# Will this change to a Trainium2 kernel pass its check?

The kernel runs 3 model parts in a row (whispe, codegen350, persimmon) on the 8 cores of one Trainium2 chip. It is written with Tile and Bass and kept as a source tree under src/, which a build step joins into one file. The check builds it, runs it in the instruction-level simulator with the race detector on, and compares the outputs with a reference. The source before the change passes.

## The change

~~~diff
--- a/src/codegen350/qkv.py
+++ b/src/codegen350/qkv.py
@@ -3,7 +3,7 @@
 from src.common.ffn import scale_block
 from src.common.landing import hidden
 from src.common.types import PARTS, SLICE
-def project(k, bank):
+def project(k, bank, beside):
     nc, h, raw = k.nc, hidden(k, "e.h0", 64), k.take("c.raw")
     k.take("c.turn")
     ps = [k.banks.f32(f"c_{x}", bank + i) for i, x in enumerate("qkv")]
@@ -11,6 +11,7 @@
         k.live["c.arrived"] = scale_block(k, h, kb, k["c.ga"], k["c.ba"])
         for i, x in enumerate("qkv"):
             nc.tensor.matmul(ps[i][:, 0, :], lhsT=k[f"c.w{x}"][:, kb, :], rhs=h[:, :, kb, :], start=kb == 0, stop=kb == 7)
+    beside()
     for i, x in enumerate("qkv"):
         own = raw[:, i, :].rearrange("p (j s t) -> p s j t", s=8, t=SLICE)
         got = ps[i][:, 0, :].rearrange("p (s j t) -> p s j t", s=8, t=SLICE)
--- a/src/common/finish.py
+++ b/src/common/finish.py
@@ -4,16 +4,22 @@
 ROW = 2048
 def send_partial(k, got, part, after=None):
     k.exchange.scatter(got, part, "R (S t) c -> S (R t) c", after)
-def reduce_rows(k, pair, parts, rows, bias, residuals, at=0):
-    nc, sel, last = k.nc, k.consts.select, len(parts) - 1
-    halves = [(slice(512 * n, 512 * (n + 1)), ps[rows, 0, :]) for n, ps in enumerate(pair)]
-    for wide, out in halves:
+def begin_sums(k, pair, rows, bias, residuals, at=0):
+    for n, ps in enumerate(pair):
+        wide, out = slice(512 * n, 512 * (n + 1)), ps[rows, 0, :]
         add_row(k, out, bias, slice(at + wide.start, at + wide.stop), start=True, stop=False)
         for one in residuals:
-            nc.tensor.matmul(out, lhsT=k.consts.ident[:, rows], rhs=one[:, wide], start=False, stop=False)
+            k.nc.tensor.matmul(out, lhsT=k.consts.ident[:, rows], rhs=one[:, wide], start=False, stop=False)
+def end_sums(k, pair, parts, rows):
     for i, (j, got) in enumerate(parts):
-        for wide, out in halves:
-            nc.tensor.matmul(out, lhsT=sel[:, j, rows], rhs=got[:, wide], start=False, stop=i == last)
+        for n, ps in enumerate(pair):
+            k.nc.tensor.matmul(
+                ps[rows, 0, :], lhsT=k.consts.select[:, j, rows], rhs=got[:, 512 * n : 512 * (n + 1)],
+                start=False, stop=i == len(parts) - 1,
+            )
+def reduce_rows(k, pair, parts, rows, bias, residuals, at=0):
+    begin_sums(k, pair, rows, bias, residuals, at)
+    end_sums(k, pair, parts, rows)
 def collect(k, box, rows, after=None):
     k.exchange.gather(box[:, :, :], rows, "R p c -> S R p c", after)
 def copy_rows(k, out, pair, rows):
--- a/src/schedule.py
+++ b/src/schedule.py
@@ -83,6 +83,8 @@
     lead.step(16)
     lead.store()
     lead.step(8)
+    k.take("p.scaled")
+    p_fold.weights(k, (0,), alone=True)
     w_out.send(k, w.TRAIL, turn_trail, "e.h1", "w.hl1", shared=False)
     lead.run()
     k.stream.run_behind(p_plan.DOWN_LOADS[:2], k["w.arrived0"])
@@ -90,26 +92,26 @@
     w_down.run(k, LEAD, PLAN["w.down"])
     for j in LEAD:
         w_down.send(k, j)
-    trail.step(32)
-    k.take("p.scaled")
-    p_fold.weights(k, range(2, 6))
-    trail.store()
     k.nc.scalar.preload_act_table_set(EXP_SET)
     k.take_rows("w.y", w.LEAD.stop)
-    w_hand.total(k, w.LEAD, LEAD, PLAN["w.total"][0])
+    w_hand.begin(k, w.LEAD, PLAN["w.total"][0])
+    trail.step(24)
+    p_fold.weights(k, range(2, 6))
+    w_hand.end(k, w.LEAD, LEAD)
     c_norm.norm(k)
+    trail.step(8)
+    c_norm.send(k, PLAN["c.turn"])
+    fold.step(8)
+    trail.store()
     w_down.run(k, TRAIL, PLAN["w.down_trail"])
-    c_norm.send(k, PLAN["c.turn"])
+    k.nc.scalar.preload_act_table_set(EXP_SET)
 def second_layer(k):
     fold = k.fold
-    p_fold.weights(k, (6, 7, 0))
     w_hand.store(k, w.LEAD)
     c_attend.prepare(k)
     k.take_rows("c.y", 0)
-    fold.step(8)
     add_constant = fold.turn()
-    warm(k, PLAN["w.warm"], 12)
-    c_qkv.project(k, PLAN["c.project"])
+    c_qkv.project(k, PLAN["c.project"], lambda: p_fold.weights(k, (6, 7)))
     k.stream.run_behind(p_plan.DOWN_LOADS[2:], k["c.arrived"])
     for j in TRAIL:
         w_down.send(k, j, k["c.arrived"])
@@ -136,7 +138,8 @@
     c_down.send(k, 3)
     c_attend.weights(k, 0, nothing)
     c_attend.values(k, 0)
-    w_hand.total(k, w.TRAIL, TRAIL, PLAN["w.total"][1])
+    w_hand.begin(k, w.TRAIL, PLAN["w.total"][1])
+    w_hand.end(k, w.TRAIL, TRAIL)
     c_hand.total(k, c.LEAD, C_LEAD, PLAN["c.total"][0])
     return add_constant
 def third_layer(k, add_constant):
--- a/src/whispe/hand_over.py
+++ b/src/whispe/hand_over.py
@@ -1,13 +1,14 @@
-from src.common.finish import collect, copy_rows, reduce_rows
+from src.common.finish import begin_sums, collect, copy_rows, end_sums
 from src.common.finish import store as store_rows
 from src.common.landing import partial
 from src.common.params import row
 def load(k, group):
     row(k, "w.bdn", k.ins["whispe_b_down"], group)
-def total(k, rows, tiles, bank):
+def begin(k, rows, bank):
     k.live[f"w.total{rows.start}"] = pair = k.banks.pair("w_sum", bank)
-    parts = [(j, partial(k, "e.got", 1024 * j, 1024)) for j in tiles]
-    reduce_rows(k, pair, parts, rows, "w.bdn", (k["w.hi"], k["w.lo"]))
+    begin_sums(k, pair, rows, "w.bdn", (k["w.hi"], k["w.lo"]))
+def end(k, rows, tiles):
+    end_sums(k, k[f"w.total{rows.start}"], [(j, partial(k, "e.got", 1024 * j, 1024)) for j in tiles], rows)
 def store(k, rows):
     copy_rows(k, k["w.y"], k[f"w.total{rows.start}"], rows)
 def to_rank0(k, rows, after=None):
~~~

## Review

The change moves the w_hand partial sums, p_fold.weights calls and c_norm.send in the first two layers of src/schedule.py. What is the order of calls before these edits?

~~~text
$ cat -n src/schedule.py | sed -n '1,80p'
1	from src.codegen350 import attend as c_attend
2	from src.codegen350 import config as c
3	from src.codegen350 import down as c_down
4	from src.codegen350 import ffn_up as c_up
5	from src.codegen350 import hand_over as c_hand
6	from src.codegen350 import norm_in as c_norm
7	from src.codegen350 import plan as c_plan
8	from src.codegen350 import qkv as c_qkv
9	from src.codegen350 import rotary as c_rotary
10	from src.common import landing
11	from src.common.banks import PLAN
12	from src.common.norms import EXP_SET
13	from src.common.transpose import warm
14	from src.persimmon import down as p_down
15	from src.persimmon import ffn_up as p_up
16	from src.persimmon import finish as p_finish
17	from src.persimmon import fold as p_fold
18	from src.persimmon import norm_in as p_norm
19	from src.persimmon import plan as p_plan
20	from src.whispe import attend as w_attend
21	from src.whispe import config as w
22	from src.whispe import ffn_down as w_down
23	from src.whispe import ffn_up as w_up
24	from src.whispe import hand_over as w_hand
25	from src.whispe import norm_in as w_norm
26	from src.whispe import out_proj as w_out
27	from src.whispe import plan as w_plan
28	from src.whispe import qkv as w_qkv
29	STAGES = (
30	    "start", "w.norm", "w.qkv", "w.attend", "w.out", "w.up", "w.down", "w.hand", "c.norm", "w.late", "c.qkv", 
31	    "c.attend", "c.up", "c.down", "w.last", "c.hand", "p.norm", "c.late", "p.up", "p.down", "p.finish", "end",
32	)
33	LEAD, TRAIL = range(4), range(4, 6)
34	C_LEAD, C_TRAIL = range(2, 4), range(2)
35	def shards():
36	    return {**w_plan.SHARDS, **c_plan.SHARDS, **p_plan.SHARDS}
37	def buffers(tables):
38	    weights = [*w_plan.WEIGHTS, *c_plan.WEIGHTS, *p_plan.WEIGHTS]
39	    return [*tables, *landing.BUFFERS, *weights, *w_plan.WORK, *c_plan.WORK, *p_plan.WORK]
40	def load(k):
41	    group = []
42	    w_norm.load(k)
43	    for one in (w_qkv.load, w_out.load, w_hand.load, c_norm.load, c_hand.load, p_finish.load):
44	        one(k, group)
45	    k.nc.scalar.preload_act_table_set(EXP_SET)
46	    k.stream.run(w_plan.LOADS[:3])
47	    k.stream.small(k.nc.sync, group)
48	    k.stream.run(w_plan.LOADS[3:] + c_plan.LOADS)
49	    for one in (w_up.load, c_up.load, p_up.load):
50	        one(k)
51	    w_attend.prepare(k)
52	    k.take_rows("w.xl", w.MINE)
53	    k.consts.late()
54	def nothing():
55	    pass
56	def run(k):
57	    w_norm.run(k, w_qkv.Projections(k).step)
58	    k.stream.run(p_plan.UP_LOADS)
59	    k.local_rows(k["w.xl"], k.ins["whispe_x"], w.TILES)
60	    c_rotary.load(k)
61	    p_norm.load(k)
62	    w_attend.run(k)
63	    k.consts.selectors()
64	    c_rotary.tables(k)
65	    p_norm.widen(k)
66	    w_out.prepare(k)
67	    k.fold = p_fold.Fold(k, PLAN["p.row"])
68	    warm(k, PLAN["w.warm"], 3)
69	    k.fold.step(4)
70	    first_feed_forward(k)
71	    third_layer(k, second_layer(k))
72	def first_feed_forward(k):
73	    fold, (out_lead, out_trail), (turn_lead, turn_trail) = k.fold, PLAN["w.out"], PLAN["w.turn2"]
74	    w_out.project(k, w.LEAD, out_lead)
75	    fold.step(10)
76	    w_out.measure(k, w.LEAD)
77	    w_out.send(k, w.LEAD, turn_lead, "e.h0", "w.hl0")
78	    w_out.keep(k, w.LEAD)
79	    w_out.project(k, w.TRAIL, out_trail)
80	    fold.step(10)
~~~

What do the later lines of the file call, and in what order, before and after the moved calls?

~~~text
$ cat -n src/schedule.py | sed -n '81,160p'
81	    w_out.measure(k, w.TRAIL)
82	    lead, trail = (w_up.start(k, *x) for x in ((w.LEAD, "e.h0", PLAN["w.up"][0], 2), (w.TRAIL, "e.h1", PLAN["w.up"][1], 4)))
83	    lead.step(16)
84	    lead.store()
85	    lead.step(8)
86	    w_out.send(k, w.TRAIL, turn_trail, "e.h1", "w.hl1", shared=False)
87	    lead.run()
88	    k.stream.run_behind(p_plan.DOWN_LOADS[:2], k["w.arrived0"])
89	    w_out.keep(k, w.TRAIL)
90	    w_down.run(k, LEAD, PLAN["w.down"])
91	    for j in LEAD:
92	        w_down.send(k, j)
93	    trail.step(32)
94	    k.take("p.scaled")
95	    p_fold.weights(k, range(2, 6))
96	    trail.store()
97	    k.nc.scalar.preload_act_table_set(EXP_SET)
98	    k.take_rows("w.y", w.LEAD.stop)
99	    w_hand.total(k, w.LEAD, LEAD, PLAN["w.total"][0])
100	    c_norm.norm(k)
101	    w_down.run(k, TRAIL, PLAN["w.down_trail"])
102	    c_norm.send(k, PLAN["c.turn"])
103	def second_layer(k):
104	    fold = k.fold
105	    p_fold.weights(k, (6, 7, 0))
106	    w_hand.store(k, w.LEAD)
107	    c_attend.prepare(k)
108	    k.take_rows("c.y", 0)
109	    fold.step(8)
110	    add_constant = fold.turn()
111	    warm(k, PLAN["w.warm"], 12)
112	    c_qkv.project(k, PLAN["c.project"])
113	    k.stream.run_behind(p_plan.DOWN_LOADS[2:], k["c.arrived"])
114	    for j in TRAIL:
115	        w_down.send(k, j, k["c.arrived"])
116	    w_hand.to_rank0(k, w.LEAD)
117	    w_hand.to_output(k, w.LEAD, LEAD)
118	    lead, trail = (c_up.start(k, rows, bank) for rows, bank in zip((c.LEAD, c.TRAIL), PLAN["c.up"]))
119	    lead.step(4)
120	    c_qkv.turns(k, PLAN["c.swap"], lambda: lead.step(10))
121	    c_qkv.values(k, PLAN["c.values"])
122	    c_attend.maxima(k, 1, lambda: lead.step(4))
123	    c_attend.max_row(k, 1, nothing)
124	    c_attend.weights(k, 1, lambda: trail.step(3))
125	    c_attend.values(k, 1)
126	    trail.step(32)
127	    lead.store()
128	    trail.store()
129	    k.nc.scalar.preload_act_table_set(EXP_SET)
130	    c_attend.maxima(k, 0, nothing)
131	    c_down.run(k, 2)
132	    c_down.send(k, 2)
133	    c_attend.max_row(k, 0, nothing)
134	    p_fold.weights(k, (1,), alone=True)
135	    c_down.run(k, 3)
136	    c_down.send(k, 3)
137	    c_attend.weights(k, 0, nothing)
138	    c_attend.values(k, 0)
139	    w_hand.total(k, w.TRAIL, TRAIL, PLAN["w.total"][1])
140	    c_hand.total(k, c.LEAD, C_LEAD, PLAN["c.total"][0])
141	    return add_constant
142	def third_layer(k, add_constant):
143	    p_norm.norm(k)
144	    w_hand.store(k, w.TRAIL)
145	    c_down.run(k, 0)
146	    p_norm.send(k, PLAN["p.turn"])
147	    c_hand.store(k, c.LEAD)
148	    c_down.run(k, 1)
149	    add_constant()
150	    p_up.run(k)
151	    for j in C_TRAIL:
152	        c_down.send(k, j, k["p.arrived"])
153	    c_hand.to_rank0(k, c.LEAD, k["p.arrived"])
154	    w_hand.to_rank0(k, w.TRAIL, k["p.arrived"])
155	    w_hand.to_output(k, w.TRAIL, TRAIL)
156	    c_hand.to_output(k, c.LEAD, C_LEAD)
157	    p_down.run(k, range(2))
158	    c_hand.total(k, c.TRAIL, C_TRAIL, PLAN["c.total"][1])
159	    c_hand.store(k, c.TRAIL)
160	    c_hand.to_rank0(k, c.TRAIL)
~~~

PLAN is imported from src/common/banks.py. Which banks belong to w.total, w.up, w.down_trail, c.turn, p.row and the others?

~~~text
$ cat -n src/common/banks.py | sed -n '1,80p'
1	from src.common.types import BF16, F32, PARTS
2	BANK = 2048
3	WIDE = 512
4	PLAN = {
5	    "w.turn": (4, 5, 6, 7), "w.k": 0, "w.q": 2, "w.v": (6, 7),
6	    "w.attend": {"s": (0, 2), "st": (4, 5), "av": 6, "row": 7},
7	    "w.angle": 6, "w.warm": 5, "p.row": 6,
8	    "w.out": (2, 0), "w.turn2": (4, 2),
9	    "w.up": (2, 2), "w.down": (2, 4, 0, 2), "w.total": (0, 0), "w.down_trail": (2, 4),
10	    "c.turn": 2, "c.project": 3, "c.swap": 3, "c.values": 5,
11	    "c.up": (0, 2), "c.attend": {"s": (4, 5), "st": (4, 5), "av": 6, "row": 6},
12	    "c.down": (4, 6, 0, 2), "c.total": (2, 6),
13	    "p.turn": 4, "p.up": 0, "p.down": (4, 6, 0, 2), "p.total": (4, 6),
14	}
15	class Banks:
16	    def __init__(self, pool):
17	        self.pool = pool
18	    def f32(self, name, bank, count=1, parts=PARTS):
19	        assert 0 <= bank and bank + count <= 8
20	        return self.pool.tile([parts, count, WIDE], F32, offset=bank * BANK, name=name)
21	    def pair(self, name, bank):
22	        return [self.f32(f"{name}{n}", bank + n) for n in range(2)]
23	    def bf16(self, name, bank, shape):
24	        return self.pool.tile(list(shape), BF16, offset=bank * BANK, name=name)
~~~

The change calls p_fold.weights with (0,) and alone=True early, and with (6, 7) from inside the projection. What does that function read and write, and what does Fold.step use?

~~~text
$ cat -n src/persimmon/fold.py | sed -n '1,80p'
1	from src.common.types import ACT, ALU, F32, PARTS
2	BLOCKS, HALVES = 8, 2
3	def block(k, half, fb):
4	    return k[f"p.wup{2 * half + fb // 4}"][:, fb % 4, :]
5	class Fold:
6	    def __init__(self, k, bank):
7	        self.k, self.row = k, k.banks.pair("p_row", bank)
8	        self.products = self._products()
9	    def _products(self):
10	        k, last = self.k, HALVES * BLOCKS - 1
11	        for i in range(last + 1):
12	            half, fb = divmod(i, BLOCKS)
13	            for n, ps in enumerate(self.row):
14	                k.nc.tensor.matmul(
15	                    ps[:1, 0, :], lhsT=k["p.bm"][:, half, fb : fb + 1], rhs=block(k, half, fb)[:, 512 * n : 512 * (n + 1)],
16	                    start=i == 0, stop=i == last,
17	                )
18	                yield
19	    def step(self, count):
20	        for _ in range(count):
21	            next(self.products, None)
22	    def turn(self):
23	        k, nc, row = self.k, self.k.nc, self.k.take("p.row")
24	        for n, ps in enumerate(self.row):
25	            nc.scalar.copy(out=row[:, 512 * n : 512 * (n + 1)], in_=ps[:1, 0, :])
26	        column, k.live["p.bias"] = (k.small.tile([PARTS, BLOCKS], F32, name=f"p_{x}", bufs=1) for x in ("column", "bias"))
27	        box = nc.dram_tensor("p_constant", [PARTS * BLOCKS], F32)
28	        nc.sync.dma_start(out=box[:].rearrange("(o n) -> o n", o=1), in_=row[:, :])
29	        with nc.allow_non_contiguous_dma(reason="small vector"):
30	            nc.sync.dma_start(out=column[:], in_=box[:].rearrange("(m p) -> p m", p=PARTS))
31	        return lambda: nc.vector.tensor_tensor(out=k["p.bias"][:], in0=column[:], in1=k["p.bup"][:], op=ALU.add)
32	def weights(k, blocks, alone=False):
33	    for fb in blocks:
34	        _weights(k, fb, alone)
35	def _weights(k, fb, alone):
36	    one, two, part = block(k, 0, fb), block(k, 1, fb), k["p.scaled"]
37	    gains = [k["p.gm32"][:, half, fb : fb + 1] for half in range(HALVES)]
38	    if alone:
39	        k.nc.vector.tensor_scalar(out=part[:, fb % 2, :], in0=two, scalar1=gains[1], scalar2=None, op0=ALU.mult)
40	    else:
41	        k.nc.scalar.activation(out=part[:, fb % 2, :], in_=two, func=ACT.Copy, scale=gains[1])
42	    k.nc.vector.scalar_tensor_tensor(out=one, in0=one, scalar=gains[0], in1=part[:, fb % 2, :], op0=ALU.mult, op1=ALU.add)
~~~

src/common/banks.py places a tile at bank times 2048 bytes, and PLAN gives w.total (0, 0) and w.up (2, 2). src/persimmon/fold.py lines 36 to 42 rewrite half 0 of p.wup in place. How does the pipeline of step, store and run take its banks?

~~~text
$ cat -n src/common/ffn.py | sed -n '1,44p'
1	from src.common.types import ALU, PARTS, SLICE
2	def scale_block(k, h, kb, gain, bias):
3	    at = h[:, :, kb, :]
4	    return k.nc.vector.tensor_scalar(
5	        out=at, in0=at, scalar1=gain[:, kb : kb + 1], scalar2=bias[:, kb : kb + 1], op0=ALU.mult, op1=ALU.add
6	    )
7	class Up:
8	    def __init__(self, k, name, h, w, hid, bank, group, emit, before=None):
9	        self.k, self.name, self.h, self.w, self.hid = k, name, h, w, hid
10	        self.bank, self.group, self.emit, self.before = bank, group, emit, before
11	        self.ready, self.products = [], self._products()
12	    def _products(self):
13	        k, h, n, group = self.k, self.h, 8 * self.h.shape[3], self.group
14	        per = 512 // n
15	        blocks = h.shape[2]
16	        for first in range(0, len(self.hid), group):
17	            ps = [k.banks.f32(f"{self.name}{i}", self.bank + first // per + i) for i in range(group // per)]
18	            at = [ps[i // per][:, 0, n * (i % per) : n * (i % per + 1)] for i in range(group)]
19	            order = [(kb, i) for kb in range(blocks) for i in range(group)]
20	            if first:
21	                order = [(kb, i) for i in range(group) for kb in range(blocks)]
22	            for kb, i in order:
23	                if self.before and first == 0 and i == 0:
24	                    self.before(kb)
25	                m = first + i
26	                k.nc.tensor.matmul(
27	                    at[i], lhsT=self.w[:, kb, PARTS * m : PARTS * (m + 1)], rhs=h[:, :, kb, :],
28	                    start=kb == 0 and i % per == 0, stop=kb == blocks - 1, skip_group_check=per > 1,
29	                )
30	                if kb == blocks - 1 and i % per == per - 1:
31	                    self.ready += [(m - d, at[i - d]) for d in reversed(range(per))]
32	                yield
33	    def step(self, count):
34	        for _ in range(count):
35	            next(self.products, None)
36	    def store(self):
37	        split = "p (s j t) -> p s j t"
38	        while self.ready:
39	            m, pre = self.ready.pop(0)
40	            self.emit(m, self.hid[m].rearrange("p (j s t) -> p s j t", s=8, t=SLICE), pre.rearrange(split, s=8, t=SLICE))
41	    def run(self):
42	        for _ in self.products:
43	            self.store()
44	        self.store()
~~~

The change splits trail.step(32) into 24 and 8 around w_hand.end and c_norm.norm. What does src/whispe/ffn_up.py start, and which activation function does it use?

~~~text
$ cat -n src/whispe/ffn_up.py | sed -n '1,16p'
1	from src.common.ffn import Up, scale_block
2	from src.common.landing import hidden
3	from src.common.params import tall_columns
4	from src.common.types import ACT
5	from src.whispe.config import HIDDEN
6	def load(k):
7	    tall_columns(k, "w.bup", k.ins["whispe_b_up"], HIDDEN // 128)
8	def start(k, rows, landing, bank, group):
9	    h = hidden(k, landing, rows.stop - rows.start)
10	    def emit(m, out, pre):
11	        k.nc.scalar.activation(out=out, in_=pre, func=ACT.Gelu_apprx_tanh, bias=k["w.bup"][:, m : m + 1])
12	    def before(kb):
13	        k.live[f"w.arrived{rows.start}"] = scale_block(k, h, kb, k["w.gm"], k["w.bm"])
14	    tiles = [k.live.get(f"w.hid{m}") or k.take(f"w.hid{m}") for m in range(HIDDEN // 128)]
15	    positions = [t[:, 8 * rows.start : 8 * rows.stop] for t in tiles]
16	    return Up(k, "w_up", h, k["w.wup"], positions, bank, group, emit, before)
~~~

src/common/ffn.py lines 36 to 40 read PSUM only in store, and the changed order puts trail.store behind c_norm.send, whose bank PLAN gives as 2, the bank of w.up. What does src/codegen350/norm_in.py place there and in what order?

~~~text
$ cat -n src/codegen350/norm_in.py | sed -n '1,13p'
1	from src.codegen350.config import MINE
2	from src.common.landing import hidden
3	from src.common.norms import RowNorm
4	from src.common.params import columns
5	from src.common.transpose import BLOCKS, turn_rows
6	def load(k, group):
7	    columns(k, "c.ga", k.ins["codegen350_g_a"], BLOCKS, group)
8	    columns(k, "c.ba", k.ins["codegen350_b_a"], BLOCKS, group)
9	def norm(k):
10	    RowNorm(k, k["w.total0"], MINE).write(k.take("c.z"))
11	def send(k, bank):
12	    own, to = k.take("c.hl"), hidden(k, "e.h0", 64)
13	    turn_rows(k, "c_turn", bank, own, k["c.z"], MINE, lambda half: k.exchange.gather_blocks(to, own[:], half))
~~~

src/common/ffn.py line 17 forms banks from the width of h, which comes from hidden. What is its shape in src/common/landing.py, and how large are e.h0 and e.h1?

~~~text
$ cat -n src/common/landing.py | sed -n '1,24p'
1	from src.common.arena import Buffer
2	from src.common.types import BF16
3	BUFFERS = [
4	    Buffer("e.mix", (128, 768), BF16, "start", "end"),
5	    Buffer("e.h0", (128, 4096), BF16, "start", "end"),
6	    Buffer("e.h1", (128, 2048), BF16, "start", "end"),
7	    Buffer("e.got", (128, 6144), BF16, "start", "end"),
8	]
9	BOXES = {
10	    "e.w0": (8, 64, 1024), "e.w64": (8, 32, 1024), "e.c32": (8, 32, 1024), "e.c0": (8, 32, 1024),
11	}
12	SENDS = 32
13	def allocate(k):
14	    for b in BUFFERS:
15	        k.take(b.name)
16	    for name, shape in BOXES.items():
17	        k.live[name] = k.nc.dram_tensor(name.replace(".", "_"), list(shape), BF16, addr_space="Shared")
18	    return [k[b.name][:] for b in BUFFERS] + [k[name][:, :, :] for name in BOXES]
19	def mixed(k, lo, hi):
20	    return k["e.mix"][:, 8 * lo : 8 * hi].rearrange("p (r c) -> p r c", r=8)
21	def hidden(k, name, rows):
22	    return k[name][:, : 64 * rows].rearrange("p (r b c) -> p r b c", r=8, b=8)
23	def partial(k, name, at, width):
24	    return k[name][:, at : at + width]
~~~

The turn tile of the send is in question. How does src/common/transpose.py take and size its PSUM tile?

~~~text
$ cat -n src/common/transpose.py | sed -n '1,21p'
1	BLOCKS = 8
2	def turn(k, out, z, rows, block):
3	    src = z[rows, :].rearrange("t (p k) -> t k p", k=BLOCKS)[:, block, :]
4	    k.nc.tensor.matmul(out, lhsT=src, rhs=k.consts.ident[rows, rows], start=True, stop=True)
5	def turn_rows(k, name, bank, out, z, rows, send, shared=True):
6	    n = rows.stop - rows.start
7	    for half in range(2):
8	        ps = k.banks.f32(name, bank + half)
9	        for i in range(BLOCKS // 2):
10	            turn(k, ps[:, 0, n * i : n * (i + 1)], z, rows, BLOCKS // 2 * half + i)
11	        at = slice(BLOCKS // 2 * half, BLOCKS // 2 * (half + 1))
12	        turned = ps[:, 0, : n * BLOCKS // 2].rearrange("p (b t) -> p b t", t=n)
13	        if half and shared:
14	            k.nc.scalar.copy(out=out[:, at, :], in_=turned)
15	        else:
16	            k.nc.vector.tensor_copy(out=out[:, at, :], in_=turned)
17	        send(half)
18	def warm(k, bank, count):
19	    ps = k.banks.f32("warm", bank)
20	    for _ in range(count):
21	        k.nc.tensor.matmul(ps[:, 0, :], lhsT=k.consts.ones[:, :128], rhs=k.consts.ones[:], start=True, stop=True)
~~~

The pool places each tile at a fixed offset, by src/common/banks.py lines 20 and 24. Where is the overlap of a new tile with an older one treated, and how is the older one released?

~~~text
$ grep -rnE 'release|overlap|offset=' docs
(library or docs, not printed)
~~~

docs/trainium-docs/programming-models/02-tile.md lines 48 to 61 treat tiles placed by hand. For h of 32 rows, src/common/ffn.py lines 13 to 17 give n = 8 x 32 = 256, per = 2 and banks 2 and 3, the two of c.turn. What happens to an access to the older tile after the newer one has been written?

~~~text
$ cat -n docs/trainium-docs/programming-models/02-tile.md | sed -n '28,80p'
(library or docs, not printed)
~~~

The Tile page says that a first write waits for the last use of earlier tiles on its bytes. Which pools, and which scheduler setting, does src/main.py open for PSUM?

~~~text
$ cat -n src/main.py | sed -n '1,33p'
1	from concourse import mybir
2	from src import schedule
3	from src.common import landing
4	from src.common.arena import Arena, Buffer
5	from src.common.banks import Banks
6	from src.common.consts import Consts
7	from src.common.exchange import Exchange, open_exchange
8	from src.common.kit import Kit
9	from src.common.params import ROWS_SHAPE
10	from src.common.pipeline import Pipeline
11	from src.common.stream import Stream
12	from src.common.types import BF16
13	ORDERED = {mybir.EngineType.PE, mybir.EngineType.Activation, mybir.EngineType.DVE, mybir.EngineType.Pool}
14	TABLES = [
15	    Buffer("k.ident", (128, 128), BF16, "start", "end"),
16	    Buffer("k.select", (128, 6, 96), BF16, "start", "end"),
17	    Buffer("k.swap", (128, 128), BF16, "start", "end"),
18	    Buffer("k.mask_q", (128, 128), BF16, "start", "end"),
19	    Buffer("k.mask_k", (128, 128), BF16, "start", "end"),
20	    Buffer("k.ones", (128, 512), BF16, "start", "end"),
21	    Buffer("k.rows", ROWS_SHAPE, BF16, "start", "end"),
22	]
23	def input_shard_spec():
24	    return schedule.shards()
25	def tile_stack_whispe_codegen350_persimmon_kernel(tc, ins, outs):
26	    with tc.sbuf_pool(name="arena", bufs=1) as sbuf, tc.sbuf_pool(name="small", bufs=2) as small, tc.psum_pool(name="banks", bufs=1) as psum:
27	        k = Kit(tc, tc.nc, ins, outs, Arena(sbuf, schedule.buffers(TABLES), schedule.STAGES), Banks(psum), small)
28	        k.stream, k.pipeline = Stream(k), Pipeline(k)
29	        with open_exchange(tc, landing.allocate(k), landing.SENDS) as handle, tc.manual_schedule(engines=ORDERED):
30	            k.exchange = Exchange(k, handle)
31	            k.consts = Consts(k)
32	            schedule.load(k)
33	            schedule.run(k)
~~~

src/main.py lines 13 and 29 keep the written order on four engines. The one trail.store for w_up is line 96 of src/schedule.py, and the change moves it behind c_norm.send. c_turn takes banks 2 and 3, which w_up still holds. Does the build order this?

## Verdict

1. The change puts trail.step(24), w_hand.end, c_norm.norm, trail.step(8) and c_norm.send ahead of trail.store.
2. Banks: w.up trail starts at bank 2 (banks.py line 9) with group 4, n = 8 x 32 = 256 and per = 512 / 256 = 2, so ffn.py line 17 takes banks 2 and 3 for all four blocks. Their readers are the Gelu activations of trail.store (whispe/ffn_up.py line 11). turn_rows takes banks 2 and 2 + 1 = 3 for c_turn (transpose.py line 8).
3. Before, trail.store came ahead of c_norm.send, so the Gelus came first. Now the first c_turn matmul on PE must wait for the last use of w_up in its bank (02-tile.md line 48), a later Gelu on ScalarE. The send of half 1 puts a scalar.copy (transpose.py line 14) ahead of those Gelus on ScalarE, and manual_schedule (main.py lines 13 and 29) keeps that order. The copy waits for the c_turn matmuls, they for the Gelus, and the Gelus for the copy: a cycle.
4. Fold blocks: 4 + 10 + 10 = 24 products precede weights(0), and fold.py lines 11 to 16 read half 0 in the first 16; only half 0 is rewritten: closed.
5. The cycle weighs most and the build likely reports it.

Forecast: deadlock.

## The check

~~~text
tile_stack_whispe_codegen350_persimmon.py: 43 modules, 1396 lines
E   concourse.bass_interp.DeadlockException: Deadlock detected!
E   Tile c_turn_1160 (needed by I-1161, InstMatmult from src/common/transpose.py:4) is waiting for a slot of tag 'offset=4096 bytes=2048 bufs=1 align_bytes=32' of pool 'banks' (bufs=1); all of that tag's slots are held by w_up0_1088.
E   If the tiles on a line above must be live at the same time, raise bufs= for their tag or give some of them another tag.
E   If tiles on the same bytes must be live at the same time, give one of them other bytes, for example with offset= or a larger ring window.
Core 0 deadlocked waiting for tile slot c_turn_1160 (space=PSUM, bytes=262144, tag=Some("offset=4096 bytes=2048 bufs=1 align_bytes=32_banks_101")) in I-1161
(cores stuck: [0]; every core's waits and its program are in check.log)
1 failed
~~~

## Finding the cause

The check answered with a deadlock in Tile's scheduler: c_turn waits in bank 2 for w_up0. Which further waits does check.log list, and is c_turn the one slot that is missing?

~~~text
$ cat -n check.log | sed -n '1,80p'
1	INFO:   [tile-sched] seeded slot tags at schedule_block entry: 128
2	Core 0, ins I-1162, InstMatmult from src/common/transpose.py:4 deadlocked waiting for instruction I-1161, InstMatmult from src/common/transpose.py:4 to start in instruction I-1162
3	Core 0, ins I-1163, InstMatmult from src/common/transpose.py:4 deadlocked waiting for instruction I-1161, InstMatmult from src/common/transpose.py:4 to start in instruction I-1163
4	Core 0, ins I-1163, InstMatmult from src/common/transpose.py:4 deadlocked waiting for instruction I-1162, InstMatmult from src/common/transpose.py:4 to start in instruction I-1163
5	Core 0, ins I-1164, InstMatmult from src/common/transpose.py:4 deadlocked waiting for instruction I-1161, InstMatmult from src/common/transpose.py:4 to start in instruction I-1164
6	Core 0, ins I-1164, InstMatmult from src/common/transpose.py:4 deadlocked waiting for instruction I-1163, InstMatmult from src/common/transpose.py:4 to start in instruction I-1164
7	Core 0, ins I-1164, InstMatmult from src/common/transpose.py:4 deadlocked waiting for instruction I-1162, InstMatmult from src/common/transpose.py:4 to start in instruction I-1164
8	Core 0, ins I-1165, InstTensorCopy from src/common/transpose.py:16 deadlocked waiting for instruction I-1164, InstMatmult from src/common/transpose.py:4 to complete in instruction I-1165
9	Core 0, ins I-1165, InstTensorCopy from src/common/transpose.py:16 deadlocked waiting for instruction I-1161, InstMatmult from src/common/transpose.py:4 to complete in instruction I-1165
10	Core 0, ins I-1165, InstTensorCopy from src/common/transpose.py:16 deadlocked waiting for instruction I-1163, InstMatmult from src/common/transpose.py:4 to complete in instruction I-1165
11	Core 0, ins I-1165, InstTensorCopy from src/common/transpose.py:16 deadlocked waiting for instruction I-1162, InstMatmult from src/common/transpose.py:4 to complete in instruction I-1165
12	Core 0, ins I-1166, InstRemoteDMABroadcastHostgenTriggerAnt from src/common/exchange.py:8 deadlocked waiting for instruction I-1165, InstTensorCopy from src/common/transpose.py:16 to complete in instruction I-1166
13	Core 0, ins I-1167, InstRemoteWaitInc from src/common/exchange.py:11 deadlocked waiting for instruction I-1166, InstRemoteDMABroadcastHostgenTriggerAnt from src/common/exchange.py:8 to complete in instruction I-1167
14	Core 0, ins I-1169, InstMatmult from src/common/transpose.py:4 deadlocked waiting for instruction I-1164, InstMatmult from src/common/transpose.py:4 to start in instruction I-1169
15	Core 0, ins I-1170, InstMatmult from src/common/transpose.py:4 deadlocked waiting for instruction I-1169, InstMatmult from src/common/transpose.py:4 to start in instruction I-1170
16	Core 0, ins I-1171, InstMatmult from src/common/transpose.py:4 deadlocked waiting for instruction I-1169, InstMatmult from src/common/transpose.py:4 to start in instruction I-1171
[cut]
~~~

A cure that keeps the send ahead of the Gelus could try two other banks for c_turn, and PLAN shows banks 4 and 5. Which lines over the whole of src/ take PSUM tiles or use c.turn?

~~~text
$ grep -rnE 'banks\.(f32|pair|bf16)|PLAN\[' src
src/schedule.py:67:    k.fold = p_fold.Fold(k, PLAN["p.row"])
src/schedule.py:68:    warm(k, PLAN["w.warm"], 3)
src/schedule.py:73:    fold, (out_lead, out_trail), (turn_lead, turn_trail) = k.fold, PLAN["w.out"], PLAN["w.turn2"]
src/schedule.py:82:    lead, trail = (w_up.start(k, *x) for x in ((w.LEAD, "e.h0", PLAN["w.up"][0], 2), (w.TRAIL, "e.h1", PLAN["w.up"][1], 4)))
src/schedule.py:92:    w_down.run(k, LEAD, PLAN["w.down"])
src/schedule.py:97:    w_hand.begin(k, w.LEAD, PLAN["w.total"][0])
src/schedule.py:103:    c_norm.send(k, PLAN["c.turn"])
src/schedule.py:106:    w_down.run(k, TRAIL, PLAN["w.down_trail"])
src/schedule.py:114:    c_qkv.project(k, PLAN["c.project"], lambda: p_fold.weights(k, (6, 7)))
src/schedule.py:120:    lead, trail = (c_up.start(k, rows, bank) for rows, bank in zip((c.LEAD, c.TRAIL), PLAN["c.up"]))
src/schedule.py:122:    c_qkv.turns(k, PLAN["c.swap"], lambda: lead.step(10))
src/schedule.py:123:    c_qkv.values(k, PLAN["c.values"])
src/schedule.py:141:    w_hand.begin(k, w.TRAIL, PLAN["w.total"][1])
src/schedule.py:143:    c_hand.total(k, c.LEAD, C_LEAD, PLAN["c.total"][0])
src/schedule.py:149:    p_norm.send(k, PLAN["p.turn"])
src/schedule.py:161:    c_hand.total(k, c.TRAIL, C_TRAIL, PLAN["c.total"][1])
src/common/transpose.py:8:        ps = k.banks.f32(name, bank + half)
src/common/transpose.py:19:    ps = k.banks.f32("warm", bank)
src/common/attention.py:8:        self.k, self.tag, self.tokens, self.causal, self.banks = k, tag, tokens, causal, PLAN[f"{tag}.attend"]
src/common/attention.py:24:        ps = k.banks.f32(f"{self.tag}_s", self._next("s"), self.wide)
src/common/attention.py:36:        ps = k.banks.f32(f"{self.tag}_row", self.banks["row"])
src/common/attention.py:45:        ps = k.banks.f32(f"{self.tag}_st", self._next("st"))
src/common/attention.py:64:        ps = k.banks.f32(f"{self.tag}_av", self.banks["av"])
src/common/ffn.py:17:            ps = [k.banks.f32(f"{self.name}{i}", self.bank + first // per + i) for i in range(group // per)]
src/common/pipeline.py:15:                pair = pairs_at.get(bank) or k.banks.pair(name, bank)
src/whispe/norm_in.py:34:    ps = k.banks.f32("w_turn", PLAN["w.turn"][fb % 4])
src/whispe/norm_in.py:49:    warm(k, PLAN["w.k"], 34)
src/whispe/hand_over.py:8:    k.live[f"w.total{rows.start}"] = pair = k.banks.pair("w_sum", bank)
src/whispe/out_proj.py:17:    k.live[f"w.sum{rows.start}"] = pair = k.banks.pair("w_out", bank)
src/whispe/attend.py:47:            qkv.values(k, n, PLAN["w.v"][n == 1])
src/whispe/qkv.py:16:                self.ps[x] = k.banks.f32(f"w_{x}", PLAN[f"w.{x}"] + half)
src/whispe/qkv.py:31:    ps = k.banks.f32("w_v", bank)
src/persimmon/down.py:11:        jobs.append((PLAN["p.down"][turn], pairs, j, k.take(f"p.part{turn}")))
src/persimmon/ffn_up.py:25:        ps = {m: k.banks.f32("p_up", PLAN["p.up"] + m // 2) for m in tiles[::2]}
src/persimmon/fold.py:7:        self.k, self.row = k, k.banks.pair("p_row", bank)
src/persimmon/finish.py:11:    cols, pair = slice(1024 * half, 1024 * (half + 1)), k.banks.pair("p_sum", PLAN["p.total"][half])
src/codegen350/down.py:7:    k.pipeline.run("c_down", [mix, k["c.wo"], *hid, k["c.wdn"]], [(PLAN["c.down"][j], pairs, at, part)])
src/codegen350/hand_over.py:8:    k.live[f"c.total{rows.start}"] = pair = k.banks.pair("c_sum", bank)
src/codegen350/rotary.py:17:        ps = k.banks.bf16("c_angle", PLAN["w.angle"] + i, [PARTS, TILES, PARTS])
src/codegen350/rotary.py:23:    ps = k.banks.f32("c_swap", bank)
(42 lines in all)
~~~

The early p_fold.weights(0) and k.take of p.scaled now precede the send and keep of the trail rows in src/whispe/out_proj.py. Which tiles and engines do those functions use?

~~~text
$ cat -n src/whispe/out_proj.py | sed -n '1,34p'
1	from src.common.landing import hidden, mixed
2	from src.common.norms import RowNorm
3	from src.common.params import add_row, columns, row
4	from src.common.transpose import BLOCKS, turn_rows
5	from src.common.types import ALU
6	from src.whispe.config import MINE
7	def load(k, group):
8	    row(k, "w.bo", k.ins["whispe_b_o"], group)
9	    columns(k, "w.gm", k.ins["whispe_g_m"], BLOCKS, group)
10	    columns(k, "w.bm", k.ins["whispe_b_m"], BLOCKS, group)
11	def prepare(k):
12	    k.take("w.z")
13	    for name in ("w.hi", "w.lo"):
14	        k.take_rows(name, MINE)
15	def project(k, rows, bank):
16	    nc, wo, mixg = k.nc, k["w.wo"], mixed(k, rows.start, rows.stop)
17	    k.live[f"w.sum{rows.start}"] = pair = k.banks.pair("w_out", bank)
18	    for half, ps in enumerate(pair):
19	        cols, out = slice(512 * half, 512 * (half + 1)), ps[rows, 0, :]
20	        add_row(k, out, "w.bo", cols, start=True, stop=False)
21	        nc.tensor.matmul(out, lhsT=k.consts.ident[:, rows], rhs=k["w.xl"][:, cols], start=False, stop=False)
22	        for r in range(8):
23	            nc.tensor.matmul(out, lhsT=mixg[:, r, :], rhs=wo[:, r, cols], start=False, stop=r == 7)
24	def measure(k, rows):
25	    k.live[f"w.norm{rows.start}"] = RowNorm(k, k[f"w.sum{rows.start}"], rows)
26	def send(k, rows, bank, landing, hl, shared=True):
27	    k[f"w.norm{rows.start}"].write(k["w.z"], shared)
28	    own, to = k.take(hl), hidden(k, landing, rows.stop - rows.start)
29	    turn_rows(k, "w_turn2", bank, own, k["w.z"], rows, lambda half: k.exchange.gather_blocks(to, own[:], half), shared)
30	def keep(k, rows):
31	    for half, ps in enumerate(k[f"w.sum{rows.start}"]):
32	        cols, x = slice(512 * half, 512 * (half + 1)), ps[rows, 0, :]
33	        k.nc.scalar.copy(out=k["w.hi"][rows, cols], in_=x)
34	        k.nc.vector.tensor_tensor(out=k["w.lo"][rows, cols], in0=x, in1=k["w.hi"][rows, cols], op=ALU.subtract)
~~~

The printed error names no slot but c_turn. out_proj.py writes w.z in send, before c_norm. Banks 4 and 5 are held by w.up lead and by w.down before the send, with readers written earlier. Does c_turn in banks 4 and 5 let the build go through?

The message names c_turn, needed by a matmul of src/common/transpose.py line 4, and w_up0 as the holder of offset 4096, bank 2. The change moves c_norm.send ahead of trail.store in src/schedule.py, while PLAN still gives c.turn bank 2. The trail tiles w_up0 and w_up1 lie in banks 2 and 3, and their readers are the Gelus of trail.store. I-1161 waits for a Gelu of trail.store; the Gelus wait on ScalarE behind the copy of transpose.py line 14; that copy waits for the matmuls that stand behind I-1161 on PE. The cycle never opens. Banks 0 and 1 still hold w_sum and banks 6 and 7 p_row; banks 4 and 5 had their last reads in the copies of the lead w_down, written before.

~~~diff
--- a/src/common/banks.py
+++ b/src/common/banks.py
@@ -7,7 +7,7 @@
     "w.angle": 6, "w.warm": 5, "p.row": 6,
     "w.out": (2, 0), "w.turn2": (4, 2),
     "w.up": (2, 2), "w.down": (2, 4, 0, 2), "w.total": (0, 0), "w.down_trail": (2, 4),
-    "c.turn": 2, "c.project": 3, "c.swap": 3, "c.values": 5,
+    "c.turn": 4, "c.project": 3, "c.swap": 3, "c.values": 5,
     "c.up": (0, 2), "c.attend": {"s": (4, 5), "st": (4, 5), "av": 6, "row": 6},
     "c.down": (4, 6, 0, 2), "c.total": (2, 6),
     "p.turn": 4, "p.up": 0, "p.down": (4, 6, 0, 2), "p.total": (4, 6),
~~~

The build likely goes through, since c_turn waits in banks 4 and 5 only for copies that stand earlier, and the trailing w_down pair in bank 4 waits for the copies of c_turn, also earlier. The check likely passes, with the send still ahead of the Gelus.

~~~text
tile_stack_whispe_codegen350_persimmon.py: 43 modules, 1396 lines
Relative error of output 0 in the simulator: 3.462e-03
Relative error of output 1 in the simulator: 4.902e-03
Relative error of output 2 in the simulator: 5.746e-03
1 passed
~~~

## Why

The change moved c_norm.send ahead of trail.store in src/schedule.py, while PLAN in src/common/banks.py kept c.turn at bank 2, where w_up0 still awaited its Gelu reads in trail.store. The build's message shows the first c_turn matmul, I-1161, waiting for the slot held by w_up0. By the written order, those Gelus stood on ScalarE behind the half-1 copy of src/common/transpose.py line 14, which needs matmuls written after I-1161 on PE; this closes the cycle. With c.turn at bank 4 as the only edit and the new order kept, the check passed.

To carry away: in these runs c_turn at bank 2 held with trail.store written before c_norm.send and failed with it written after, and that later order held with c_turn at bank 4.

Read before the verdict: src/schedule.py:1-80, src/schedule.py:81-160, src/common/banks.py:1-80, src/persimmon/fold.py:1-80, src/common/ffn.py:1-44, src/whispe/ffn_up.py:1-16, src/codegen350/norm_in.py:1-13, src/common/landing.py:1-24, src/common/transpose.py:1-21, docs/trainium-docs/programming-models/02-tile.md:28-80, src/main.py:1-33.
